# Will this change to a Trainium2 kernel pass its check?

The kernel runs 3 model parts in a row (fnetl, yuan, dsdec) on the 8 cores of one Trainium2 chip. It is written with Tile and Bass and kept as a source tree under src/, which a build step joins into one file. The check builds it, runs it in the instruction-level simulator with the race detector on, and compares the outputs with a reference. The source before the change passes.

## The change

~~~diff
--- a/src/dsdec/new_token.py
+++ b/src/dsdec/new_token.py
@@ -2,27 +2,29 @@
 from src.common.layout import cols
 from src.dsdec.config import DOWN, KC, LATENT, MINE
 ACTF, ALU, BF = mybir.ActivationFunctionType, mybir.AluOpType, mybir.dt.bfloat16
-def run(kit, rows_bank, turned_bank, key_bank):
+def latent_row(kit, rows_bank):
     nc, a, pe, act, dve = kit.nc, kit.arena, kit.pe, kit.act, kit.dve
-    ident, stat = a["CB"], a["STAT"]
     rows = a.bank(rows_bank, 576, rows=MINE, dtype=BF)
     for r in range(8):
-        ins = nc.tensor.transpose(rows[:, DOWN * r : DOWN * r + DOWN], a["GQ"][:DOWN, r, 30:33], ident[:DOWN, :DOWN])
+        ins = nc.tensor.transpose(rows[:, DOWN * r : DOWN * r + DOWN], a["GQ"][:DOWN, r, 30:33], a["CB"][:DOWN, :DOWN])
     pe.hold(nc.scalar, pe.tick(ins))
-    total, log, rate = (stat[:MINE, 48 + j : 49 + j] for j in range(3))
+    total, log, rate = (a["STAT"][:MINE, 48 + j : 49 + j] for j in range(3))
     act.tick(nc.scalar.activation(a["DR"][:MINE, :LATENT], rows[:, :LATENT], ACTF.Square, accum_out=total))
     act.chain()
     act.tick(nc.scalar.activation(log, total, ACTF.Ln, bias=a["EPS"][:MINE], scale=1.0 / LATENT))
     act.chain()
     act.hold(nc.vector, act.tick(nc.scalar.activation(rate, log, ACTF.Exp, scale=-0.5)))
     lat = a["LNB"][:MINE, :]
-    dve.hold(nc.tensor, dve.tick(nc.vector.scalar_tensor_tensor(lat, rows[:, :LATENT], rate, a["GCR"][:, :], ALU.mult, ALU.mult)))
-    turned = a.bank(turned_bank, 4 * KC, dtype=BF)
+    return dve.tick(nc.vector.scalar_tensor_tensor(lat, rows[:, :LATENT], rate, a["GCR"][:, :], ALU.mult, ALU.mult))
+def turned(kit, made, turned_bank, key_bank):
+    nc, a, pe, dve = kit.nc, kit.arena, kit.pe, kit.dve
+    dve.hold(nc.tensor, made)
+    out = a.bank(turned_bank, 4 * KC, dtype=BF)
     for k in range(KC):
-        nc.tensor.transpose(turned[:, 4 * k : 4 * k + 3], a["LNB"][:MINE, cols(k)], ident[:MINE, :MINE])
+        nc.tensor.transpose(out[:, 4 * k : 4 * k + 3], a["LNB"][:MINE, cols(k)], a["CB"][:MINE, :MINE])
     key = a.bank(key_bank, MINE, rows=64)
     ins = nc.tensor.matmul(key, a["M3S"][:DOWN, :], a["GQ"][:DOWN, 7, 30:33], start=True, stop=True)
     pe.hold(nc.vector, pe.tick(ins))
-    nc.vector.tensor_copy(a["LNT"][:, 0:KC, :], turned.rearrange("p (k b) -> p k b", b=4)[:, :, 0:3])
+    nc.vector.tensor_copy(a["LNT"][:, 0:KC, :], out.rearrange("p (k b) -> p k b", b=4)[:, :, 0:3])
     return dve.tick(nc.vector.tensor_copy(a["LNT"][:64, KC, :], key))
 
--- a/src/dsdec/stage_attend.py
+++ b/src/dsdec/stage_attend.py
@@ -5,18 +5,15 @@
 from src.dsdec.config import KC, MINE, TILES
 ACTF, ALU, AX, BF = mybir.ActivationFunctionType, mybir.AluOpType, mybir.AxisListType, mybir.dt.bfloat16
 ROWS = 96
-def scores(kit):
-    nc, a, pe = kit.nc, kit.arena, kit.pe
-    counts = []
-    for half in range(2):
-        cols = slice(512 * half, 512 * half + 512)
-        for k in range(KC + 1):
-            for b in range(MINE):
-                q, keys = (a["QP"][:, k, b, :], a["LATT"][:, k, b, cols]) if k < KC else (a["QP"][:64, k, b, :], a["ROTT"][:64, b, cols])
-                out = a.bank(half, 512)[32 * b : 32 * b + 32, :]
-                ins = nc.tensor.matmul(out, q, keys, start=k == 0, stop=k == KC)
-        counts.append(pe.tick(ins))
-    return counts
+def scores(kit, half):
+    nc, a = kit.nc, kit.arena
+    cols = slice(512 * half, 512 * half + 512)
+    for k in range(KC + 1):
+        for b in range(MINE):
+            q, keys = (a["QP"][:, k, b, :], a["LATT"][:, k, b, cols]) if k < KC else (a["QP"][:64, k, b, :], a["ROTT"][:64, b, cols])
+            out = a.bank(half, 512)[32 * b : 32 * b + 32, :]
+            ins = nc.tensor.matmul(out, q, keys, start=k == 0, stop=k == KC)
+    return kit.pe.tick(ins)
 def new_score(kit):
     nc, a, pe = kit.nc, kit.arena, kit.pe
     for b in range(MINE):
@@ -83,10 +80,13 @@
         got = a["GQ"][:, :, 0:30].rearrange("p r (k h) -> p k r h", h=2)
         queries = a["QP"][:, :, :, 0:16].rearrange("p k b (r h) -> p (k b) r h", h=2)
         placed = dve.tick(nc.vector.tensor_copy(queries, got))
+        row = new_token.latent_row(kit, 5)
         dve.hold(nc.tensor, placed)
-        counts = scores(kit)
+        counts = [scores(kit, 0)]
         kit.stream.feed(until="WD3", after=(pe, counts[0]))
-        dve.hold(nc.tensor, new_token.run(kit, 5, 7, 3))
+        turned = new_token.turned(kit, row, 7, 3)
+        counts.append(scores(kit, 1))
+        dve.hold(nc.tensor, turned)
         counts.append(new_score(kit))
         done, fresh, rate = softmax(kit, counts)
         pe.hold(nc.scalar, context(kit, done, fresh))
--- a/src/dsdec/stage_ffn.py
+++ b/src/dsdec/stage_ffn.py
@@ -9,6 +9,7 @@
         ident, total = a["CB"][:, :128], a.bank(0, KD * B)
         pe.tick(nc.tensor.matmul(total, ident, a["GX"][:, LAST, :], start=True, stop=False))
         s.ends(pe, a["GX"])
+        kit.warm(s, 4, 4)
         dve.tick(zero_tail(nc.vector, a["HID3"]))
         for r in range(8):
             ins = nc.tensor.matmul(total, ident, a["GO"][:, r, :], start=False, stop=r == 7)
@@ -20,6 +21,7 @@
         dve.chain()
         dve.hold(nc.tensor, small_norm.run(kit, a["X4"][:], "dsdec_g_m", a.bank(7, B), squared=squared))
         nc.scalar.preload_act_table(ACTF.Silu)
+        pe.hold(nc.sync)
         gate, up = (a.bank(bank, len(FT) * B).rearrange("p (m t) -> p m t", m=len(FT)) for bank in (1, 2))
         for out, name in ((gate, "WG3"), (up, "WU3")):
             for m, (first, count) in enumerate(FT):
--- a/src/dsdec/stage_finish.py
+++ b/src/dsdec/stage_finish.py
@@ -5,6 +5,7 @@
     nc, a, pe, act, dve = kit.nc, kit.arena, kit.pe, kit.act, kit.dve
     with kit.section("dsdec_finish") as s:
         total = a.bank(0, KD * B)
+        kit.warm(s, 4, 4)
         for r in range(8):
             ins = nc.tensor.matmul(total, a["CB"][:, :128], a["GX"][:, r, :], start=r == 0, stop=r == 7)
         pe.hold(nc.vector, pe.tick(ins))
--- a/src/dsdec/stage_queries.py
+++ b/src/dsdec/stage_queries.py
@@ -18,6 +18,7 @@
         for j, (first, count) in enumerate(((0, 128), (192, 128), (128, 64), (320, 64))):
             ins = contract(kit, heads[:count, j, :], a["WQ3"], first, count, h)
         pe.hold(nc.scalar, pe.tick(ins))
+        kit.stream.feed(20, after=(pe, 1))
         nc.scalar.copy(a["QB"][:, 0:2, :], heads[:, 0:2, :])
         raw = act.tick(nc.scalar.copy(a["QB"][:64, 2:4, :], heads[:64, 2:4, :]))
         down = a.bank(1, B, rows=DOWN)
--- a/src/schedule.py
+++ b/src/schedule.py
@@ -30,7 +30,7 @@
     kit.exchange.scatter(*((kit.arena[f"OUT{part}"][:], kit.arena[f"IN{part}"][:]) for part in range(2)))
 def store(kit, out, rows):
     for _ in kit.exchange.on_root([mybir.EngineType.SP]):
-        kit.nc.sync.dma_start(out, rows)
+        kit.nc.sync.dma_start(out, rows, max_dma_last_dim=2048)
 def fnetl(kit):
     row = kit.nc.scalar.partition_id() * fnetl_config.ROWS
     stage_rows.run(kit, row)
@@ -62,11 +62,11 @@
     exchange.scatter((a["QS"][:], a["GQ"][:]), root=rows)
     stage_cache.turn_sequence(kit, 2)
     stage_attend.run(kit)
-    store(kit, kit.outs[1][:, :], y1[:, :])
     exchange.scatter((a["CS"][:], a["GC"][:]))
     stage_out.run(kit)
     exchange.gather((flat(a["OS"]), a["GO"][:]))
     dsdec_ffn.run(kit)
+    store(kit, kit.outs[1][:, :], y1[:, :])
     exchange.to_root(flat(a["FS"]), a["GX"][:], lambda r: a["GX"][:, r, :])
     dsdec_finish.run(kit)
     nc.sync.dma_start(kit.outs[2][:, :], a["Y2R"][:24, :])
~~~

## Review

The diff splits scores in src/dsdec/stage_attend.py into two halves and places latent_row before them and turned between them, using banks 5, 7 and 3. Which banks, waits and counts do softmax, new_score, context and the run function in that file use around these moved pieces?

~~~text
$ cat -n src/dsdec/stage_attend.py | sed -n '20,99p'
20	def new_score(kit):
21	    nc, a, pe = kit.nc, kit.arena, kit.pe
22	    for b in range(MINE):
23	        for k in range(KC + 1):
24	            rows = 128 if k < KC else 64
25	            out = a.bank(2, 1)[32 * b : 32 * b + 32, :]
26	            ins = nc.tensor.matmul(out, a["QP"][:rows, k, b, :], a["LNT"][:rows, k, b : b + 1], start=k == 0, stop=k == KC)
27	    return pe.tick(ins)
28	def softmax(kit, counts):
29	    nc, a, pe, act, dve = kit.nc, kit.arena, kit.pe, kit.act, kit.dve
30	    stat = a["STAT"]
31	    top, total = stat[:ROWS, 16:19], stat[:ROWS, 24:27]
32	    low, whole, rate = (stat[:ROWS, 32 + j : 33 + j] for j in range(3))
33	    banks = [a.bank(0, 512, rows=ROWS), a.bank(1, 512, rows=ROWS), a.bank(2, 1, rows=ROWS)]
34	    for i, bank in enumerate(banks):
35	        pe.hold(nc.vector, counts[i])
36	        dve.tick(nc.vector.tensor_reduce(top[:, i : i + 1], bank, AX.X, ALU.max))
37	    dve.chain()
38	    dve.hold(nc.scalar, dve.tick(nc.vector.tensor_reduce(low, top, AX.X, ALU.max, negate=True)))
39	    done = []
40	    for i, bank in enumerate(banks):
41	        cols = slice(512 * i, 512 * i + 512) if i < 2 else slice(1024, 1025)
42	        ins = nc.scalar.activation(a["PR"][:ROWS, cols], bank, ACTF.Exp, bias=low, accum_out=total[:, i : i + 1])
43	        done.append(act.tick(ins))
44	    act.hold(nc.vector, done[2])
45	    dve.tick(nc.vector.tensor_reduce(whole, total, AX.X, ALU.add))
46	    dve.chain()
47	    dve.tick(nc.vector.reciprocal(rate, whole))
48	    fresh = dve.tick(nc.vector.tensor_scalar_mul(a["PD"][:ROWS, :], a["CB"][:ROWS, BLOCKS : BLOCKS + 3], a["PR"][:ROWS, 1024:1025]))
49	    return done, fresh, rate
50	def context(kit, done, fresh):
51	    nc, a, pe, act, dve = kit.nc, kit.arena, kit.pe, kit.act, kit.dve
52	    ident, prt = a["CB"], a["PRT"]
53	    moved = []
54	    for half in range(2):
55	        act.hold(nc.tensor, done[half])
56	        turned = a.bank(3 + half, 4 * ROWS, dtype=BF)
57	        for t in range(4):
58	            at = 128 * (4 * half + t)
59	            ins = nc.tensor.transpose(turned[:, ROWS * t : ROWS * t + ROWS], a["PR"][:ROWS, at : at + 128], ident[:ROWS, :ROWS])
60	        line, engine = (act, nc.scalar) if half else (dve, nc.vector)
61	        copy = nc.scalar.copy if half else nc.vector.tensor_copy
62	        pe.hold(engine, pe.tick(ins))
63	        moved.append((line, line.tick(copy(prt[:, 4 * half : 4 * half + 4, :].rearrange("p t r -> p (t r)"), turned))))
64	    dve.hold(nc.tensor, fresh)
65	    last = a.bank(5, ROWS, rows=MINE, dtype=BF)
66	    pe.hold(nc.vector, pe.tick(nc.tensor.transpose(last, a["PD"][:ROWS, :], ident[:ROWS, :ROWS])))
67	    moved.append((dve, dve.tick(nc.vector.tensor_copy(prt[:MINE, TILES, :], last))))
68	    for t in range(TILES + 1):
69	        if t % 4 == 0:
70	            line, count = moved[t // 4]
71	            line.hold(nc.tensor, count)
72	        for b in range(MINE):
73	            out = a.bank(6, 512)[32 * b : 32 * b + 32, :]
74	            if t < TILES:
75	                p, lat = prt[:, t, 32 * b : 32 * b + 32], a["LAT"][:, b, t, :]
76	            else:
77	                p, lat = prt[:MINE, t, 32 * b : 32 * b + 32], a["LNB"][:MINE, :]
78	            ins = nc.tensor.matmul(out, p, lat, start=t == 0, stop=t == TILES)
79	    return pe.tick(ins)
80	def run(kit):
81	    nc, a, pe, act, dve = kit.nc, kit.arena, kit.pe, kit.act, kit.dve
82	    with kit.section("dsdec_attend") as s:
83	        got = a["GQ"][:, :, 0:30].rearrange("p r (k h) -> p k r h", h=2)
84	        queries = a["QP"][:, :, :, 0:16].rearrange("p k b (r h) -> p (k b) r h", h=2)
85	        placed = dve.tick(nc.vector.tensor_copy(queries, got))
86	        dve.hold(nc.tensor, placed)
87	        counts = scores(kit)
88	        kit.stream.feed(until="WD3", after=(pe, counts[0]))
89	        dve.hold(nc.tensor, new_token.run(kit, 5, 7, 3))
90	        counts.append(new_score(kit))
91	        done, fresh, rate = softmax(kit, counts)
92	        pe.hold(nc.scalar, context(kit, done, fresh))
93	        dve.hold(nc.scalar)
94	        mixed = act.tick(nc.scalar.mul(a["CTX"][:ROWS, :], a.bank(6, 512, rows=ROWS), rate))
95	        act.hold(nc.tensor, mixed)
96	        turned = a.bank(7, KC * ROWS, dtype=BF)
97	        for k in range(KC):
98	            ins = nc.tensor.transpose(turned[:, ROWS * k : ROWS * k + ROWS], a["CTX"][:ROWS, cols(k)], a["CB"][:ROWS, :ROWS])
99	        pe.hold(nc.vector, pe.tick(ins))
~~~

The diff shows that latent_row now sits before dve.hold(nc.tensor, placed), so the PE transposes of GQ may lose a wait; stream.feed, exchange.scatter, warm and store also matter. Where are feed, scatter, on_root, to_root, warm, hold, section and ends defined, and where are feed, warm and the exchanges called?

~~~text
$ grep -rnE 'def (feed|scatter|gather|to_root|on_root|warm|hold|tick|chain|section|ends|landed|bank|wait\w*)\b|stream\.\w+\(|kit\.warm|exchange\.\w+\(' src
src/schedule.py:22:    kit.stream.plan(fnetl_loads.plan(kit), yuan_loads.plan(kit), dsdec_loads.plan(kit))
src/schedule.py:28:    kit.exchange.gather(*((flat(kit.arena[f"{name}{part}"]), kit.arena[f"IN{part}"][:]) for part in range(2)))
src/schedule.py:30:    kit.exchange.scatter(*((kit.arena[f"OUT{part}"][:], kit.arena[f"IN{part}"][:]) for part in range(2)))
src/schedule.py:32:    for _ in kit.exchange.on_root([mybir.EngineType.SP]):
src/schedule.py:44:    kit.exchange.gather((flat(a["ZN"]), a["GZ"][:]), root=rows)
src/schedule.py:57:    exchange.gather((flat(a["Y1X"]), a["GX"][:]))
src/schedule.py:62:    exchange.scatter((a["QS"][:], a["GQ"][:]), root=rows)
src/schedule.py:66:    exchange.scatter((a["CS"][:], a["GC"][:]))
src/schedule.py:68:    exchange.gather((flat(a["OS"]), a["GO"][:]))
src/schedule.py:70:    exchange.to_root(flat(a["FS"]), a["GX"][:], lambda r: a["GX"][:, r, :])
src/common/section.py:10:        self.kit.stream.enter(self)
src/common/section.py:13:    def ends(self, line, *tensors):
src/common/kit.py:18:    def section(self, name):
src/common/kit.py:20:    def warm(self, s, bank, microseconds):
src/common/arena.py:30:    def bank(self, i, cols, *, rows=128, at=0, dtype=mybir.dt.float32):
src/common/lines.py:6:    def tick(self, instruction):
src/common/lines.py:10:    def hold(self, engine, count=None):
src/common/lines.py:12:    def chain(self):
src/common/stream.py:21:    def feed(self, size=None, *, until=None, after=None):
src/common/stream.py:47:    def hold(self, engine, *keys):
src/common/constants.py:33:    kit.stream.start(Load("IDF", a["IDF"], a["IDF"][:], table[:, 0:128]))
src/common/constants.py:37:    kit.stream.aside(engine, loads + extra)
src/common/constants.py:48:    kit.stream.hold(nc.vector, "TABF")
src/common/constants.py:50:    kit.stream.hold(nc.tensor, "VECR")
src/common/exchange.py:19:    def gather(self, *parts, root=None, pattern="R p f -> S p R f"):
src/common/exchange.py:21:    def scatter(self, *parts, root=None, pattern="R p S f -> S p R f"):
src/common/exchange.py:23:    def to_root(self, *root):
src/common/exchange.py:32:    def on_root(self, engines):
src/fnetl/stage_rows.py:13:        kit.stream.feed(until="WK")
src/fnetl/stage_ffn.py:82:        kit.warm(s, BIAS_BANK - 1, 5)
src/fnetl/stage_ffn.py:83:        kit.stream.feed(until="WV", after=(pe, 2))
src/fnetl/stage_ffn.py:84:        kit.stream.feed(24)
src/fnetl/stage_norm.py:15:        kit.warm(s, 3, 5)
src/dsdec/stage_cache.py:35:        kit.stream.aside(nc.scalar, [Load("M3S", a["M3S"], a["M3S"][8:72, :], m3)])
src/dsdec/stage_attend.py:88:        kit.stream.feed(until="WD3", after=(pe, counts[0]))
src/yuan/stage_ffn.py:13:        kit.warm(s, 7, 5)
src/yuan/stage_ffn.py:26:                kit.stream.feed(until="WO3", after=(pe, pe.tick(ins)))
src/yuan/stage_ffn.py:42:        kit.stream.feed(32, after=(pe, full))
src/yuan/stage_ffn.py:51:        kit.stream.hold(nc.tensor, "WDN")
src/yuan/stage_attention.py:8:        kit.warm(s, 7, 5)
(44 lines in all)
~~~

Definitions: feed at src/common/stream.py line 21, exchange parts at src/common/exchange.py lines 19 to 32, warm at src/common/kit.py line 20; the dsdec feed in queries is new. How does feed choose loads, wait for freed memory and use its after argument, and what engine issues it?

~~~text
$ cat -n src/common/stream.py | sed -n '1,80p'
1	from collections import namedtuple
2	RING = 12
3	Load = namedtuple("Load", "key target dst src")
4	Ticket = namedtuple("Ticket", "section sem value")
5	def kilobytes(load):
6	    return load.dst.free_nbytes() / 1024
7	class Stream:
8	    def __init__(self, tc):
9	        self.nc = tc.nc
10	        self.sems = [tc.alloc_semaphore(f"stream_{i}") for i in range(RING)]
11	        self.counts = [0] * RING
12	        self.turn = 0
13	        self.section = None
14	        self.pending, self.tickets = [], {}
15	        self.side, self.side_count = tc.alloc_semaphore("stream_side"), 0
16	    def enter(self, section):
17	        self.section, self.counts, self.side_count = section, [0] * RING, 0
18	    def plan(self, *lists):
19	        for loads in lists:
20	            self.pending += loads
21	    def feed(self, size=None, *, until=None, after=None):
22	        if after:
23	            after[0].hold(self.nc.sync, after[1])
24	        if until:
25	            size = sum(map(kilobytes, self.pending[: 1 + max(i for i, x in enumerate(self.pending) if x.key == until)]))
26	        while self.pending and size >= kilobytes(self.pending[0]) - 0.01:
27	            load = self.pending.pop(0)
28	            size -= kilobytes(load)
29	            self.start(load)
30	    def aside(self, engine, loads):
31	        for load in loads:
32	            engine.dma_start(load.dst, load.src).then_inc(self.side, 16)
33	        self.side_count += 16 * len(loads)
34	        for load in loads:
35	            self.section.at(self.side, self.side_count, (load.target,))
36	            self.tickets[load.key] = [Ticket(self.section, self.side, self.side_count)]
37	    def start(self, load):
38	        engine = self.nc.sync
39	        i = self.turn % RING
40	        self.turn += 1
41	        if self.counts[i]:
42	            engine.wait_ge(self.sems[i], self.counts[i])
43	        engine.dma_start(load.dst, load.src).then_inc(self.sems[i], 16)
44	        self.counts[i] += 16
45	        self.section.at(self.sems[i], self.counts[i], (load.target,))
46	        self.tickets.setdefault(load.key, []).append(Ticket(self.section, self.sems[i], self.counts[i]))
47	    def hold(self, engine, *keys):
48	        for ticket in (t for key in keys for t in self.tickets[key]):
49	            if ticket.section is self.section:
50	                engine.wait_ge(ticket.sem, ticket.value)
~~~

The grep placed scatter, gather, to_root and on_root in src/common/exchange.py lines 19 to 32. What waits for the arrival after each exchange, and on which semaphore counts do the exchanges run?

~~~text
$ cat -n src/common/exchange.py | sed -n '1,60p'
1	from concourse import mybir
2	from concourse.libnrt import PhysicalAddress, get_dma_mask_from_physical, logical_to_physical_core_id
3	CORES = [list(range(8))]
4	ARMS = 128
5	class Exchange:
6	    def __init__(self, tc):
7	        self.tc = tc
8	    def _send(self, parts, root=None, **form):
9	        outs = [dst for _, dst in parts] + ([root[1]] if root else [])
10	        with self.tc.collective(replica_groups=CORES, shared_outs=outs, sems=len(outs)) as cc:
11	            steps = [
12	                cc.remote_dma_broadcast_einops(dst, src, remote_sem=arrived, **form) for (src, dst), arrived in zip(parts, cc.sems)
13	            ]
14	            if root:
15	                self._to_root(cc, cc.sems[len(parts)], *root)
16	            for (_, dst), arrived, step in zip(parts, cc.sems, steps):
17	                cc.wait_inc(arrived, step, acquire=[dst])
18	        self.tc.no_sync_barrier()
19	    def gather(self, *parts, root=None, pattern="R p f -> S p R f"):
20	        self._send(parts, root, repeat=pattern)
21	    def scatter(self, *parts, root=None, pattern="R p S f -> S p R f"):
22	        self._send(parts, root, rearrange=pattern)
23	    def to_root(self, *root):
24	        self._send((), root)
25	    def _to_root(self, cc, arrived, src, dst, slot):
26	        for arm in self.tc.SwitchCoreId([mybir.EngineType.Pool], n=ARMS):
27	            rank, root = place_of(arm)
28	            engines = get_dma_mask_from_physical(int(arm), root.phys)
29	            cc.remote_dma(slot(rank), src, remote_sem=arrived, pid=root.pnc, routing_id=root.rid, dma_engine_mask=engines)
30	            if rank == 0:
31	                cc.wait_inc(arrived, sum(masks_to_root(arm)), acquire=[dst])
32	    def on_root(self, engines):
33	        for arm in self.tc.SwitchCoreId(engines, n=ARMS):
34	            if place_of(arm)[0] == 0:
35	                yield arm
36	def place_of(arm):
37	    rank = arm.logical % 8
38	    return rank, PhysicalAddress.from_phys(logical_to_physical_core_id(arm.logical - rank, arm.node_id_4))
39	def masks_to_root(arm):
40	    cores = [logical_to_physical_core_id(arm.logical + r, arm.node_id_4) for r in range(8)]
41	    return [get_dma_mask_from_physical(core, int(arm)).bit_count() for core in cores]
~~~

feed issues dma_start on SP (stream.py 21-46), each tagged with section.at; _send ends with no_sync_barrier (exchange.py 18), and each arrival is named by a cc.wait_inc with acquire inside the collective (lines 17 and 31). Does a section in src/common/section.py make every engine wait for its inputs at its opening, and how do at and ends release tiles?

~~~text
$ cat -n src/common/section.py | sed -n '1,50p'
1	class Section:
2	    def __init__(self, kit, name):
3	        self.kit, self.done = kit, {}
4	        self.guard = kit.tc.tile_critical(name=name, done=self.done)
5	    def __enter__(self):
6	        for line in self.kit.lines:
7	            line.n = 0
8	        self.kit.arena.touched.clear()
9	        self.kit.arena.used.clear()
10	        self.kit.stream.enter(self)
11	        self.guard.__enter__()
12	        return self
13	    def ends(self, line, *tensors):
14	        self.at(line.sem, line.n, tensors)
15	    def ends_all(self, *lines):
16	        for line in lines:
17	            self.ends(line, *(self.kit.arena.banks[i] for i in sorted(self.kit.arena.touched)))
18	    def at(self, sem, value, tensors):
19	        self.done.setdefault((sem, value), []).extend(t[:] for t in tensors)
20	    def last(self):
21	        for line in self.kit.lines:
22	            if line.n:
23	                line.chain()
24	                line.tick(line.engine.nop())
25	                self.at(line.sem, line.n, ())
26	    def __exit__(self, *exc):
27	        listed = {t.name for tensors in self.done.values() for t in tensors}
28	        missing = {name for name in self.kit.arena.used if self.kit.arena.placed[name].name not in listed}
29	        assert exc[0] or not missing, f"done= leaves out {sorted(missing)}: the section would drain"
30	        for line in self.kit.lines:
31	            assert exc[0] or not line.n or (line.sem, line.n) in self.done, "last() is missing"
32	        return self.guard.__exit__(*exc)
~~~

schedule.py holds the moved store of y1 and the order of stages. Where is y1 taken from, which tile does it name, and what else in src/schedule.py orders the stages?

~~~text
$ cat -n src/schedule.py | sed -n '1,80p'
1	from concourse import mybir
2	from src.common.kit import Kit
3	from src.dsdec import config as dsdec_config
4	from src.dsdec import loads as dsdec_loads
5	from src.dsdec import stage_attend, stage_cache, stage_out, stage_queries
6	from src.dsdec import stage_ffn as dsdec_ffn
7	from src.dsdec import stage_finish as dsdec_finish
8	from src.fnetl import config as fnetl_config
9	from src.fnetl import loads as fnetl_loads
10	from src.fnetl import stage_ffn, stage_norm, stage_rows
11	from src.yuan import config as yuan_config
12	from src.yuan import loads as yuan_loads
13	from src.yuan import prepare, stage_attention, stage_finish
14	from src.yuan import stage_ffn as yuan_ffn
15	from src.yuan import stage_norm as yuan_norm
16	def spec():
17	    return {**fnetl_config.SPEC, **yuan_config.SPEC, **dsdec_config.SPEC}
18	def flat(t):
19	    return t[:].rearrange("p m t -> p (m t)")
20	def run(tc, ins, outs):
21	    kit = Kit(tc, ins, outs)
22	    kit.stream.plan(fnetl_loads.plan(kit), yuan_loads.plan(kit), dsdec_loads.plan(kit))
23	    fnetl(kit)
24	    yuan(kit)
25	    dsdec(kit)
26	    assert not kit.stream.pending, kit.stream.pending[0].key
27	def gather_halves(kit, name):
28	    kit.exchange.gather(*((flat(kit.arena[f"{name}{part}"]), kit.arena[f"IN{part}"][:]) for part in range(2)))
29	def scatter_parts(kit):
30	    kit.exchange.scatter(*((kit.arena[f"OUT{part}"][:], kit.arena[f"IN{part}"][:]) for part in range(2)))
31	def store(kit, out, rows):
32	    for _ in kit.exchange.on_root([mybir.EngineType.SP]):
33	        kit.nc.sync.dma_start(out, rows)
34	def fnetl(kit):
35	    row = kit.nc.scalar.partition_id() * fnetl_config.ROWS
36	    stage_rows.run(kit, row)
37	    gather_halves(kit, "X1B")
38	    stage_ffn.run(kit)
39	    scatter_parts(kit)
40	    stage_norm.run(kit)
41	def yuan(kit):
42	    a = kit.arena
43	    rows = (a["Y0R"][:80, :], a["Y0G"][:], lambda r: a["Y0G"][:, r, :])
44	    kit.exchange.gather((flat(a["ZN"]), a["GZ"][:]), root=rows)
45	    prepare.turn_angles(kit, 0)
46	    stage_attention.run(kit)
47	    store(kit, kit.outs[0][:, :].rearrange("(r p) f -> p r f", r=8), a["Y0G"][:])
48	    scatter_parts(kit)
49	    yuan_norm.run(kit)
50	    gather_halves(kit, "H2T")
51	    yuan_ffn.run(kit)
52	    scatter_parts(kit)
53	    stage_cache.prepare_weights(kit)
54	    stage_finish.run(kit)
55	def dsdec(kit):
56	    nc, a, exchange = kit.nc, kit.arena, kit.exchange
57	    exchange.gather((flat(a["Y1X"]), a["GX"][:]))
58	    stage_cache.turn_sequence(kit, 1)
59	    stage_queries.run(kit)
60	    y1 = nc.dram_tensor("y1_rows", [320, 2048], mybir.dt.bfloat16)
61	    rows = (a["Y1R"][:40, :], y1[:, :], lambda r: y1[40 * r : 40 * r + 40, :])
62	    exchange.scatter((a["QS"][:], a["GQ"][:]), root=rows)
63	    stage_cache.turn_sequence(kit, 2)
64	    stage_attend.run(kit)
65	    store(kit, kit.outs[1][:, :], y1[:, :])
66	    exchange.scatter((a["CS"][:], a["GC"][:]))
67	    stage_out.run(kit)
68	    exchange.gather((flat(a["OS"]), a["GO"][:]))
69	    dsdec_ffn.run(kit)
70	    exchange.to_root(flat(a["FS"]), a["GX"][:], lambda r: a["GX"][:, r, :])
71	    dsdec_finish.run(kit)
72	    nc.sync.dma_start(kit.outs[2][:, :], a["Y2R"][:24, :])
~~~

The new warm(s, 4, 4) in two sections and the count arguments of hold need their definitions. What does kit.warm in src/common/kit.py write, tick or wait on, and how does kit.section build a section?

~~~text
$ cat -n src/common/kit.py | sed -n '1,60p'
1	from src.common.arena import Arena
2	from src.common.exchange import Exchange
3	from src.common.lines import Line
4	from src.common.section import Section
5	from src.common.stream import Stream
6	class Kit:
7	    def __init__(self, tc, ins, outs):
8	        self.tc, self.nc, self.ins, self.outs = tc, tc.nc, ins, outs
9	        nc = tc.nc
10	        self.pe = Line(tc, nc.tensor, "pe")
11	        self.act = Line(tc, nc.scalar, "act")
12	        self.dve = Line(tc, nc.vector, "dve")
13	        self.pool = Line(tc, nc.gpsimd, "pool")
14	        self.lines = (self.pe, self.act, self.dve, self.pool)
15	        self.arena = Arena(nc)
16	        self.stream = Stream(tc)
17	        self.exchange = Exchange(tc)
18	    def section(self, name):
19	        return Section(self, name)
20	    def warm(self, s, bank, microseconds):
21	        nc, zero = self.nc, self.arena["ZERO"]
22	        for _ in range(round(microseconds / 0.11)):
23	            ins = nc.tensor.matmul(self.arena.bank(bank, 256), zero[:, :128], zero[:], start=True, stop=True)
24	        self.pe.tick(ins)
25	        s.ends(self.pe, zero)
~~~

warm writes 36 matmuls into its bank from ZERO, ticks once and lists ZERO (kit.py 20-25). Four possible hazards: the feed of 20 overwrites bytes still read; latent_row's PE reads of GQ lose a wait; ZERO is dead in late sections; warm shifts PE counts. SPEC comes from config through schedule.py 16-17: does config place the loads' targets, ZERO and LNB?

~~~text
$ cat -n src/dsdec/config.py | sed -n '1,80p'
1	B, D, HEADS, LATENT, TURNED, PAST = 24, 2048, 16, 512, 64, 1024
2	MINE = B // 8
3	KD = D // 128
4	KC = LATENT // 128
5	TILES = PAST // 128
6	DOWN = 72
7	HID = 5472 // 8
8	FT = [(128 * m, min(128, HID - 128 * m)) for m in range(6)]
9	SCALE = 0.072168784
10	LAST = 7
11	ROW = 36
12	ALL = ("core_a", "core_b", "hbm")
13	SPEC = {
14	    "dsdec_w_q": (None, ALL),
15	    "dsdec_w_kv": (None, ALL),
16	    "dsdec_lat_past": (ALL, None, None),
17	    "dsdec_rot_past": (ALL, None, None),
18	    "dsdec_w_uk": (None, ALL, None),
19	    "dsdec_w_uv": (None, ALL, None),
20	    "dsdec_w_o": (ALL, None),
21	    "dsdec_w_gate": (None, ALL),
22	    "dsdec_w_up": (None, ALL),
23	    "dsdec_w_down": (ALL, None),
24	}
~~~

config.py showed shapes, other constants and input layouts, not placement. schedule.py line 22 builds the pending list, with dsdec_loads.plan last. Which loads, in which order, stand in the dsdec list, and does WD3 come after them?

~~~text
$ cat -n src/dsdec/loads.py | sed -n '1,60p'
1	from src.common import layout
2	from src.common.stream import Load
3	from src.dsdec.config import HID, KC, MINE, TILES
4	def cache(kit):
5	    a, ins, out = kit.arena, kit.ins, []
6	    for b in range(MINE):
7	        whole = ins["dsdec_lat_past"][b].rearrange("(p t) c -> p t c", t=TILES)
8	        out += [Load("LAT", a["LAT"], a["LAT"][:, b, t : t + 4], whole[:, t : t + 4]) for t in (0, 4)]
9	    rot = ins["dsdec_rot_past"][:, :, :].rearrange("b (p t) c -> p b t c", t=TILES)
10	    return out + [Load("ROT", a["ROT"], a["ROT"][:], rot)]
11	def angles(kit):
12	    t, out = kit.arena["TURN3"], []
13	    for c, name in enumerate(("dsdec_cos", "dsdec_sin")):
14	        out += [Load("TURN3", t, t[32 * h : 32 * h + 32, c : c + 1], kit.ins[name][:, :].rearrange("o e -> e o")) for h in range(2)]
15	    return out
16	def latent(kit, place, name):
17	    return Load(place, kit.arena[place], kit.arena[place][:], kit.ins[name][:, :, :].rearrange("(k p) h e -> p k (h e)", k=KC))
18	def plan(kit):
19	    a, ins, out = kit.arena, kit.ins, angles(kit) + cache(kit)
20	    out += [latent(kit, "WUK", "dsdec_w_uk"), latent(kit, "WUV", "dsdec_w_uv")]
21	    out += layout.load(kit, "WQ3", "dsdec_w_q") + layout.load(kit, "WKV", "dsdec_w_kv")
22	    out.append(Load("GCR", a["GCR"], a["GCR"][:, :], ins["dsdec_g_c"][:].unsqueeze(0).to_broadcast([3, 512])))
23	    src = ins["dsdec_w_o"]
24	    out += [Load("WO3", a["WO3"], a["WO3"][:, h, :], src[128 * h : 128 * h + 128, :]) for h in range(2)]
25	    gate, up = layout.load(kit, "WG3", "dsdec_w_gate", 2), layout.load(kit, "WU3", "dsdec_w_up", 2)
26	    for pair in zip(gate, up):
27	        out += pair
28	    wd, src = a["WDN"], ins["dsdec_w_down"]
29	    out += [Load("WD3", wd, wd[:, k, :], src[128 * k : 128 * k + 128, :]) for k in range(5)]
30	    return out + [Load("WD3", wd, wd[: HID - 640, 5, :], src[640:HID, :])]
~~~

loads.py lines 24-30 put WO3 first, then WG3 and WU3 in turn, and last WD3 pieces into tile WDN; angles, cache, WUK, WUV, WQ3, WKV and GCR precede them. Where are WG3, WU3, WDN, ZERO, GQ, LNB and WQ3 placed?

~~~text
$ grep -rnE 'WG3|WU3|WDN|"(GQ|ZERO|LNB|WQ3|GCR)"|placed|def load|KB|after=|"(DR|LNT)"|self\.(touched|used|banks)' src
src/schedule.py:62:    exchange.scatter((a["QS"][:], a["GQ"][:]), root=rows)
src/common/section.py:28:        missing = {name for name in self.kit.arena.used if self.kit.arena.placed[name].name not in listed}
src/common/kit.py:21:        nc, zero = self.nc, self.arena["ZERO"]
src/common/arena.py:7:        self.nc, self.placed = nc, {}
src/common/arena.py:15:        self.touched = set()
src/common/arena.py:16:        self.used = set()
src/common/arena.py:17:        self.banks = [nc.alloc_psum_tensor(f"bank{i}", [128, BANK], mybir.dt.float32) for i in range(8)]
src/common/arena.py:19:        self.used.add(name)
src/common/arena.py:20:        if name not in self.placed:
src/common/arena.py:26:            self.placed[name] = self.nc.alloc_sbuf_tensor_at(name, list(shape), dtype, offset=self.start[region] + offset)
src/common/arena.py:27:        return self.placed[name]
src/common/arena.py:31:        self.touched.add(i)
src/common/arena.py:32:        whole = self.banks[i][:]
src/common/stream.py:21:    def feed(self, size=None, *, until=None, after=None):
src/common/constants.py:44:    nc.vector.memset(a["ZERO"][:], 0.0)
src/common/plan.py:39:    "GCR": ("K", 4960, (3, 512), bf),
src/common/plan.py:41:    "ZERO": ("K", 6976, (128, 256), bf),
src/common/plan.py:76:    "WDN": ("C", 0, (128, 6, 2048), bf),
src/common/plan.py:96:    "WG3": ("A", 0, (128, 16, 684), bf),
src/common/plan.py:97:    "WU3": ("A", 21888, (128, 16, 684), bf),
src/common/plan.py:100:    "WQ3": ("D", 0, (128, 16, 384), bf),
src/common/plan.py:112:    "DR": ("W2", 0, (128, 576), f32),
src/common/plan.py:125:    "GQ": ("W13", 576, (128, 8, 36), bf),
src/common/plan.py:130:    "LNT": ("W13", 2208, (128, 5, 3), bf),
src/common/plan.py:132:    "LNB": ("W13", 2272, (128, 512), bf),
src/common/layout.py:4:def load(kit, place, name, pieces=1):
src/build.py:158:def load(name):
src/fnetl/stage_rows.py:29:        s.ends(dve, *a.get("IDF", "CB", "TABF", "VECB", "YGA", "ONES_B", "EPS", "ZERO", "CTT", "PT", "VB", "VS", "CV", "LNR"))
src/fnetl/stage_ffn.py:83:        kit.stream.feed(until="WV", after=(pe, 2))
src/fnetl/stage_norm.py:11:        kit.pool.tick(zero_tail(nc.gpsimd, a["WDN"]))
src/fnetl/stage_norm.py:39:        s.ends(kit.pool, a["WDN"])
src/dsdec/stage_ffn.py:24:        for out, name in ((gate, "WG3"), (up, "WU3")):
src/dsdec/stage_ffn.py:28:            if name == "WG3":
src/dsdec/stage_ffn.py:41:                ins = nc.tensor.matmul(out[:, m, :], a["WDN"][:, k, cols(m)], a["HID3"][:, k, :], start=k == 0, stop=k == len(FT) - 1)
src/dsdec/stage_ffn.py:46:        s.ends(pe, *a.get("GO", "CB", "SQ3", "ONES_B", "H3T", "WG3", "WU3", "HID3", "WDN"))
src/dsdec/stage_attend.py:26:            ins = nc.tensor.matmul(out, a["QP"][:rows, k, b, :], a["LNT"][:rows, k, b : b + 1], start=k == 0, stop=k == KC)
src/dsdec/stage_attend.py:77:                p, lat = prt[:MINE, t, 32 * b : 32 * b + 32], a["LNB"][:MINE, :]
src/dsdec/stage_attend.py:83:        got = a["GQ"][:, :, 0:30].rearrange("p r (k h) -> p k r h", h=2)
src/dsdec/stage_attend.py:85:        placed = dve.tick(nc.vector.tensor_copy(queries, got))
src/dsdec/stage_attend.py:86:        dve.hold(nc.tensor, placed)
(68 lines in all)
~~~

arena.py 19-27 places tiles at fixed region offsets; src/common/plan.py holds the table: WG3 at A 0, WU3 at A 21888, WDN at C 0, WQ3 at D 0, DR at W2 0, GQ, LNT and LNB in W13, ZERO at K 6976. Which other tiles of the queries and attend stages share those bytes?

~~~text
$ cat -n src/common/plan.py | sed -n '64,143p'
64	    "Y0T": ("W8", 0, (128, 8, 80), bf),
65	    "Y0G": ("F", 0, (80, 8, 1024), bf),
66	    "OUT0": ("OUT", 0, (128, 8, 320), bf),
67	    "OUT1": ("OUT", 5120, (128, 8, 320), bf),
68	    "IN0": ("IN", 0, (128, 8, 320), bf),
69	    "IN1": ("IN", 5120, (128, 8, 320), bf),
70	    "WG": ("A", 0, (128, 16, 688), bf),
71	    "WU": ("A", 22016, (128, 16, 688), bf),
72	    "WQ": ("B", 0, (128, 16, 256), bf),
73	    "WK": ("B", 8192, (128, 16, 256), bf),
74	    "WV": ("B", 16384, (128, 16, 256), bf),
75	    "WO": ("B", 24576, (128, 2, 2048), bf),
76	    "WDN": ("C", 0, (128, 6, 2048), bf),
77	    "ZN": ("W12", 0, (128, 8, 40), bf),
78	    "GZ": ("IN", 0, (128, 8, 320), bf),
79	    "GZC": ("IN", 5120, (128, 8, 320), bf),
80	    "PTT": ("D", 0, (128, 2, 3, 320), bf),
81	    "V": ("D", 3840, (128, 3, 256), bf),
82	    "P": ("D", 5376, (128, 2, 3, 320), bf),
83	    "QK": ("D", 9216, (128, 4, 320), bf),
84	    "AB": ("D", 11776, (128, 2, 2, 320), bf),
85	    "MIX": ("D", 14336, (128, 2, 320), bf),
86	    "X2": ("W1", 0, (128, 16, 40), f32),
87	    "HT": ("W2", 0, (128, 16, 40), f32),
88	    "SQ2": ("W3", 0, (128, 16, 40), bf),
89	    "H2T0": ("W4", 0, (128, 8, 40), bf),
90	    "H2T1": ("W4", 640, (128, 8, 40), bf),
91	    "HID": ("W6", 0, (128, 6, 320), bf),
92	    "SG": ("W9", 0, (128, 2, 320), bf),
93	    "Y1T": ("W8", 0, (128, 16, 40), bf),
94	    "Y1R": ("W11", 0, (128, 2048), bf),
95	    "Y1X": ("W12", 0, (128, 16, 24), bf),
96	    "WG3": ("A", 0, (128, 16, 684), bf),
97	    "WU3": ("A", 21888, (128, 16, 684), bf),
98	    "LATT": ("B", 0, (128, 4, 3, 1024), bf),
99	    "ROTT": ("B", 24576, (128, 3, 1024), bf),
100	    "WQ3": ("D", 0, (128, 16, 384), bf),
101	    "WKV": ("D", 12288, (128, 16, 72), bf),
102	    "LAT": ("F", 0, (128, 3, 8, 512), bf),
103	    "ROT": ("F", 24576, (128, 3, 8, 64), bf),
104	    "WUK": ("H", 0, (128, 4, 256), bf),
105	    "WUV": ("H", 2048, (128, 4, 256), bf),
106	    "WUKT": ("H", 4096, (128, 2, 512), bf),
107	    "WO3": ("H", 6144, (128, 2, 2048), bf),
108	    "GX": ("IN", 0, (128, 8, 384), bf),
109	    "GO": ("OUT", 0, (128, 8, 384), bf),
110	    "X4": ("W1", 0, (128, 16, 24), f32),
111	    "HT3": ("W2", 0, (128, 16, 24), f32),
112	    "DR": ("W2", 0, (128, 576), f32),
113	    "SQ3": ("W3", 0, (128, 16, 24), bf),
114	    "H3T": ("W4", 0, (128, 16, 24), bf),
115	    "PR": ("W6", 0, (128, 1040), bf),
116	    "PRT": ("W6", 2080, (128, 9, 96), bf),
117	    "CTX": ("W6", 3808, (128, 512), bf),
118	    "OS": ("W7", 0, (128, 16, 24), bf),
119	    "Y2T": ("W8", 0, (128, 16, 24), bf),
120	    "SG3": ("W9", 0, (128, 6, 24), f32),
121	    "FS": ("W9", 576, (128, 16, 24), bf),
122	    "HID3": ("W9", 1344, (128, 6, 24), bf),
123	    "Y2R": ("W11", 0, (128, 2048), bf),
124	    "QS": ("W13", 0, (128, 8, 36), bf),
125	    "GQ": ("W13", 576, (128, 8, 36), bf),
126	    "CS": ("W13", 1152, (128, 8, 24), bf),
127	    "GC": ("W13", 1536, (128, 8, 24), bf),
128	    "QB": ("W13", 1920, (128, 4, 24), bf),
129	    "MX3": ("W13", 2112, (128, 2, 24), bf),
130	    "LNT": ("W13", 2208, (128, 5, 3), bf),
131	    "PD": ("W13", 2240, (128, 3), bf),
132	    "LNB": ("W13", 2272, (128, 512), bf),
133	}
~~~

plan.py shows WG3, WU3 in region A and WDN in C, apart from WQ3 and WKV in D; in W13, LNB (2272), LNT (2208) and GQ (576) are disjoint. What does Tile document about when each engine waits for a critical section's tiles, what done covers, and max_dma_last_dim?

~~~text
$ grep -rnE 'tile_critical|done=|`done`|max_dma_last_dim|critical section|first (use|access|touch|instruction)' docs
(library or docs, not printed)
~~~

The docs grep answered in part: at docs/trainium-docs/programming-models/02-tile.md line 147, a value in done is counted from where its section begins. It did not settle per-engine entry waits under done, and gave no line on max_dma_last_dim. Remaining question: does the changed kernel pass with those points open?

## Verdict

1. The change calls feed in queries with a limit of 20 KB, runs latent_row before scores, turns LNB between score halves, adds warm, a wait of SP for PE, and a later y1 store.
2. Early feed: WG3 and WU3 lie in A, WDN in C; WQ3 and WKV in D (plan.py 76, 96-101). A bare pe count of 1 therefore guards no queries weight. WG3, WU3 and WD3 total 2*21888 + 6*4096 = 68352 bytes; feeds limited to 32 and 20 KB leave WD3 pending for until.
3. Banks: context rewrites bank 5 after fresh and bank 3 after done[0] (stage_attend.py 55-66). Softmax holds each count separately (34-36). DR, LNB, LNT and GQ share no bytes (plan.py 112-132).
4. GQ on PE formerly followed placed; now that wait comes later. It relies on Tile making PE wait for the arrival; the lines that decide this were not read. Open; likely covered.
5. The y1 tensor is DRAM and goes to the exchange as the destination at the root (schedule.py 60-62), acquired in exchange.py 31; the later store likely keeps that wait.
6. Warm uses bank 4 and ZERO (K 6976), above GCR's end 5984; context uses bank 4 for its second half (stage_attend.py 56); other K tiles were not read. Whether they share ZERO's bytes is open.
7. The bare pe.hold(nc.sync) and max_dma_last_dim are open. Counts relative to entry make a stale wait unlikely to fail. The GQ risk weighs most; likely passes.

Forecast: passes.

## The check

~~~text
tile_stack_fnetl_yuan_dsdec.py: 40 modules, 1697 lines
Relative error of output 0 in the simulator: 2.731e-03
Relative error of output 1 in the simulator: 6.253e-03
Relative error of output 2 in the simulator: 6.827e-03
1 passed
~~~

## What the pass rests on

The check passed, so the answer was right, but no line shown settles which wait carried it. The changed turned in src/dsdec/new_token.py waits on the count from latent_row before it transposes LNB. Does any other hold for PE on that DVE count stand in the file, and does the line occur once?

~~~text
$ cat -n src/dsdec/new_token.py | sed -n '1,32p'
1	from concourse import mybir
2	from src.common.layout import cols
3	from src.dsdec.config import DOWN, KC, LATENT, MINE
4	ACTF, ALU, BF = mybir.ActivationFunctionType, mybir.AluOpType, mybir.dt.bfloat16
5	def latent_row(kit, rows_bank):
6	    nc, a, pe, act, dve = kit.nc, kit.arena, kit.pe, kit.act, kit.dve
7	    rows = a.bank(rows_bank, 576, rows=MINE, dtype=BF)
8	    for r in range(8):
9	        ins = nc.tensor.transpose(rows[:, DOWN * r : DOWN * r + DOWN], a["GQ"][:DOWN, r, 30:33], a["CB"][:DOWN, :DOWN])
10	    pe.hold(nc.scalar, pe.tick(ins))
11	    total, log, rate = (a["STAT"][:MINE, 48 + j : 49 + j] for j in range(3))
12	    act.tick(nc.scalar.activation(a["DR"][:MINE, :LATENT], rows[:, :LATENT], ACTF.Square, accum_out=total))
13	    act.chain()
14	    act.tick(nc.scalar.activation(log, total, ACTF.Ln, bias=a["EPS"][:MINE], scale=1.0 / LATENT))
15	    act.chain()
16	    act.hold(nc.vector, act.tick(nc.scalar.activation(rate, log, ACTF.Exp, scale=-0.5)))
17	    lat = a["LNB"][:MINE, :]
18	    return dve.tick(nc.vector.scalar_tensor_tensor(lat, rows[:, :LATENT], rate, a["GCR"][:, :], ALU.mult, ALU.mult))
19	def turned(kit, made, turned_bank, key_bank):
20	    nc, a, pe, dve = kit.nc, kit.arena, kit.pe, kit.dve
21	    dve.hold(nc.tensor, made)
22	    out = a.bank(turned_bank, 4 * KC, dtype=BF)
23	    for k in range(KC):
24	        nc.tensor.transpose(out[:, 4 * k : 4 * k + 3], a["LNB"][:MINE, cols(k)], a["CB"][:MINE, :MINE])
25	    key = a.bank(key_bank, MINE, rows=64)
26	    ins = nc.tensor.matmul(key, a["M3S"][:DOWN, :], a["GQ"][:DOWN, 7, 30:33], start=True, stop=True)
27	    pe.hold(nc.vector, pe.tick(ins))
28	    nc.vector.tensor_copy(a["LNT"][:, 0:KC, :], out.rearrange("p (k b) -> p k b", b=4)[:, :, 0:3])
29	    return dve.tick(nc.vector.tensor_copy(a["LNT"][:64, KC, :], key))
~~~

In the changed run of src/dsdec/stage_attend.py, PE also holds on placed and on the count of turned. Which holds for PE stand between latent_row and the transposes of LNB?

~~~text
$ cat -n src/dsdec/stage_attend.py | sed -n '76,106p'
76	    return pe.tick(ins)
77	def run(kit):
78	    nc, a, pe, act, dve = kit.nc, kit.arena, kit.pe, kit.act, kit.dve
79	    with kit.section("dsdec_attend") as s:
80	        got = a["GQ"][:, :, 0:30].rearrange("p r (k h) -> p k r h", h=2)
81	        queries = a["QP"][:, :, :, 0:16].rearrange("p k b (r h) -> p (k b) r h", h=2)
82	        placed = dve.tick(nc.vector.tensor_copy(queries, got))
83	        row = new_token.latent_row(kit, 5)
84	        dve.hold(nc.tensor, placed)
85	        counts = [scores(kit, 0)]
86	        kit.stream.feed(until="WD3", after=(pe, counts[0]))
87	        turned = new_token.turned(kit, row, 7, 3)
88	        counts.append(scores(kit, 1))
89	        dve.hold(nc.tensor, turned)
90	        counts.append(new_score(kit))
91	        done, fresh, rate = softmax(kit, counts)
92	        pe.hold(nc.scalar, context(kit, done, fresh))
93	        dve.hold(nc.scalar)
94	        mixed = act.tick(nc.scalar.mul(a["CTX"][:ROWS, :], a.bank(6, 512, rows=ROWS), rate))
95	        act.hold(nc.tensor, mixed)
96	        turned = a.bank(7, KC * ROWS, dtype=BF)
97	        for k in range(KC):
98	            ins = nc.tensor.transpose(turned[:, ROWS * k : ROWS * k + ROWS], a["CTX"][:ROWS, cols(k)], a["CB"][:ROWS, :ROWS])
99	        pe.hold(nc.vector, pe.tick(ins))
100	        out = a["CS"][:].rearrange("p s (k h) -> p s k h", h=2)
101	        src = turned.rearrange("p (k r) -> p k r", r=32)[:, :, 0:16].rearrange("p k (s h) -> p s k h", h=2)
102	        dve.tick(nc.vector.tensor_copy(out, src))
103	        s.ends(dve, a["CS"])
104	        s.last()
105	        s.ends(pe, *a.get("QP", "LATT", "ROTT", "GQ", "CB", "LNB", "M3S", "LNT", "PR", "PD", "PRT", "LAT", "CTX"))
106	        s.ends(act, *a.get("DR", "STAT", "EPS", "PR", "PRT", "CTX"))
~~~

hold and tick are in src/common/lines.py by the earlier grep, lines 6 to 12. Does hold(engine, count) wait for exactly that count, so that the hold on placed cannot cover the later write of LNB?

~~~text
$ cat -n src/common/lines.py | sed -n '1,20p'
1	class Line:
2	    def __init__(self, tc, engine, name):
3	        self.engine = engine
4	        self.sem = tc.alloc_semaphore(f"line_{name}")
5	        self.n = 0
6	    def tick(self, instruction):
7	        instruction.then_inc(self.sem, 1)
8	        self.n += 1
9	        return self.n
10	    def hold(self, engine, count=None):
11	        engine.wait_ge(self.sem, self.n if count is None else count)
12	    def chain(self):
13	        self.engine.wait_ge(self.sem, self.n)
~~~

new_token.py holds one wait on made, at line 21; stage_attend.py 83-87 shows PE holds on placed (line 84) and made before the LNB transposes. lines.py 10-11 calls wait_ge with the count it is given, so placed, ticked earlier, cannot cover the LNB write. Does the kernel fail when line 21 goes?

Line 21 of src/dsdec/new_token.py makes PE wait until DVE has written LNB (line 18, the tick returned as made) before the transposes at line 24 read it. The other hold on PE before them, at stage_attend.py line 84, is for placed, the DVE tick before that write. Without line 21, PE reaches the LNB transposes after scores(kit, 0) with no order against the DVE write, which itself waits for three ACT instructions. The race detector should report the read and write of LNB as unordered.

~~~diff
--- a/src/dsdec/new_token.py
+++ b/src/dsdec/new_token.py
@@ -18,7 +18,6 @@
     return dve.tick(nc.vector.scalar_tensor_tensor(lat, rows[:, :LATENT], rate, a["GCR"][:, :], ALU.mult, ALU.mult))
 def turned(kit, made, turned_bank, key_bank):
     nc, a, pe, dve = kit.nc, kit.arena, kit.pe, kit.dve
-    dve.hold(nc.tensor, made)
     out = a.bank(turned_bank, 4 * KC, dtype=BF)
     for k in range(KC):
         nc.tensor.transpose(out[:, 4 * k : 4 * k + 3], a["LNB"][:MINE, cols(k)], a["CB"][:MINE, :MINE])
~~~

Data race: the check likely ends in RaceCondition on LNB between the DVE write and the PE transposes in dsdec_attend.

~~~text
tile_stack_fnetl_yuan_dsdec.py: 40 modules, 1696 lines
E   concourse.bass_interp.WorkerRaceCondition: Worker process crashed during simulation: 1 (exit code 1), 2 (exit code 1), 3 (exit code 1), 4 (exit code 1), 5 (exit code 1), 6 (exit code 1), 7 (exit code 1), 8 (exit code 1)
E   Worker 1 raised bass_rust.RaceCondition: Single-core race (core 0)
E   READ(timed_kernel/LNB_2908) without proper synchronization with prior op WRITE(timed_kernel/LNB_2908) which is DVE instruction #144, but this READ is only synchronized with DVE instructions through #143.
E   Prior Instruction I-2909 : DVE TensorScalarPtr wait:S[stream_8]>=80 out=[dt.bfloat16@timed_kernel/LNB_2908_set:[[512, 3], [1, 512]]] in=[dt.bfloat16@bank5_set:[[1024, 3], [1, 512]], dt.float32@timed_kernel/STAT_501_set+50:[[64, 3], [1, 1]], dt.bfloat16@timed_kernel/GCR_115_set:[[512, 3], [1, 512]]] op0=AluOpType.mult reverse0=False op1=AluOpType.mult reverse1=False apply_transpose=False is_tensor_scalar_addr=False is_scalar_tensor_tensor=True is_tensor_tensor_scan=False negate_second_output=False  update:S[line_dve]++1 layer=timed_kernel
E   Current Instruction I-2934 :  PE Matmult out=[dt.bfloat16@bank7_set:[[1024, 128], [1, 3]]] in=[dt.bfloat16@timed_kernel/CB_167_set:[[640, 3], [1, 3]], dt.bfloat16@timed_kernel/LNB_2908_set:[[512, 3], [1, 128]]] start_tensor_calc=True stop_tensor_calc=True is_transpose=True tile_size=(32, 128) tile_position=(0, 0)  layer=timed_kernel
E   Prior WRITE AP: PhysicalAccessPattern(ap=[[512, 3], [1, 512]], offset=0, dtype=dt.bfloat16, dynamic_ap_info=None, memref='timed_kernel/LNB_2908', memsetref='timed_kernel/LNB_2908_set', shape_register=None, bass_ap=None)
E   Current READ AP: PhysicalAccessPattern(ap=[[512, 3], [1, 128]], offset=0, dtype=dt.bfloat16, dynamic_ap_info=None, memref='timed_kernel/LNB_2908', memsetref='timed_kernel/LNB_2908_set', shape_register=None, bass_ap=None)
E   Shadow view of prior WRITE:1683
E   Shadow view of current READ:1691
E   Prior Instruction Traceback:
E     File "test_sim_stack_fnetl_yuan_dsdec.py", line 1161, in test_tile_stack_fnetl_yuan_dsdec
E       _rtest()
E     File "test_sim_stack_fnetl_yuan_dsdec.py", line 867, in test_tile_stack_fnetl_yuan_dsdec
E       _ret = tile_stack_fnetl_yuan_dsdec_kernel(tc, ins, outs)
E     File "src/main.py:5, in tile_stack_fnetl_yuan_dsdec_kernel
E       schedule__run(tc, ins, outs)
E     File "src/schedule.py:25, in schedule__run
E       schedule__dsdec(kit)
E     File "src/schedule.py:64, in schedule__dsdec
E       dsdec_stage_attend__run(kit)
E     File "src/dsdec/stage_attend.py:83, in dsdec_stage_attend__run
E       row = dsdec_new_token__latent_row(kit, 5)
E     File "src/dsdec/new_token.py:18, in dsdec_new_token__latent_row
E       return dve.tick(nc.vector.scalar_tensor_tensor(lat, rows[:, :dsdec_config__LATENT], rate, a["GCR"][:, :], dsdec_new_token__ALU.mult, dsdec_new_token__ALU.mult))
E   Current Instruction Traceback:
E     File "test_sim_stack_fnetl_yuan_dsdec.py", line 1161, in test_tile_stack_fnetl_yuan_dsdec
E       _rtest()
E     File "test_sim_stack_fnetl_yuan_dsdec.py", line 867, in test_tile_stack_fnetl_yuan_dsdec
E       _ret = tile_stack_fnetl_yuan_dsdec_kernel(tc, ins, outs)
E     File "src/main.py:5, in tile_stack_fnetl_yuan_dsdec_kernel
E       schedule__run(tc, ins, outs)
E     File "src/schedule.py:25, in schedule__run
E       schedule__dsdec(kit)
E     File "src/schedule.py:64, in schedule__dsdec
E       dsdec_stage_attend__run(kit)
E     File "src/dsdec/stage_attend.py:87, in dsdec_stage_attend__run
E       turned = dsdec_new_token__turned(kit, row, 7, 3)
E     File "src/dsdec/new_token.py:23, in dsdec_new_token__turned
E       nc.tensor.transpose(out[:, 4 * k : 4 * k + 3], a["LNB"][:dsdec_config__MINE, common_layout__cols(k)], a["CB"][:dsdec_config__MINE, :dsdec_config__MINE])
E   caused by RuntimeError: in instruction I-2934: OpDebugInfo(OpDebugInfoData { op_name: None, tensorizer_id: None, filename: Some("tile_stack_fnetl_yuan_dsdec.py"), lineno: Some(485), bass_funcname: Some("dsdec_new_token__turned"), kernel_name: Some("test_tile_stack_fnetl_yuan_dsdec:timed_kernel"), 
E   (The other workers' errors are in this exception's `raised`, and on stderr.)
1 failed
~~~

## Why

In src/dsdec/new_token.py the change splits the old run: latent_row has DVE write LNB and returns that tick, and turned, given it as made, has PE wait for it on line_dve before its transposes read LNB. The hold on placed in src/dsdec/stage_attend.py names the DVE tick before that write, so it does not cover it. The changed kernel passed; with the hold on made removed, the check reported RaceCondition on LNB: the read was synchronized with DVE only through instruction 143, and the write was 144. The runs do not isolate the early feed, the warm matmuls, the SP hold, the store changes or the GQ reads ahead of placed. The PE transposes of LNB passed behind a wait for the tick of its write, and raced with that wait removed and the hold on placed left.

Read before the verdict: src/dsdec/stage_attend.py:20-99, src/common/stream.py:1-80, src/common/exchange.py:1-60, src/common/section.py:1-50, src/schedule.py:1-80, src/common/kit.py:1-60, src/dsdec/config.py:1-80, src/dsdec/loads.py:1-60, src/common/plan.py:64-143.
